# Will this change to a Trainium2 kernel pass its check?

The kernel runs 3 model parts in a row (ditl, santa, persimmon) on the 8 cores of one Trainium2 chip. It is written with Tile and Bass and kept as a source tree under src/, which a build step joins into one file. The check builds it, runs it in the instruction-level simulator with the race detector on, and compares the outputs with a reference. The source before the change passes.

## The change

~~~diff
--- a/src/common/exchange.py
+++ b/src/common/exchange.py
@@ -1,4 +1,6 @@
-from src.common.types import ADD
+from concourse import mybir
+from concourse.replica_groups import get_cc_xor_peer_info
+from src.common.types import CORES
 class Due:
     total = {}
 def _land(cc, slot, inc, wait, acquire, sources=()):
@@ -12,7 +14,12 @@
 def scatter(cc, slot, dst, src, pattern, wait=True, acquire=None, **sizes):
     inc = cc.remote_dma_broadcast_einops(dst, src, remote_sem=cc.sems[slot], rearrange=pattern, sizes=sizes or None)
     _land(cc, slot, inc, wait, dst if acquire is None else acquire)
-def reduce(cc, slot, dst, src, pattern, **sizes):
-    inc = cc.remote_dma_broadcast_einops(dst, src, remote_sem=cc.sems[slot], reduce=pattern, op=ADD, sizes=sizes or None)
-    _land(cc, slot, inc, True, dst, [src])
+def to_core_0(env, cc, slot, dst, src):
+    for arm in env.tc.SwitchCoreId([mybir.EngineType.Pool], n=128):
+        rank = arm.logical % CORES
+        peers = [get_cc_xor_peer_info(arm.logical - rank + r, r, node_id_4=arm.node_id_4) for r in range(CORES)]
+        to = peers[rank]
+        cc.remote_dma(dst[rank], src, remote_sem=cc.sems[slot], pid=to.peer_pid, routing_id=to.peer_routing_id, dma_engine_mask=to.peer_dma_mask)
+        if rank == 0:
+            cc.wait_inc(cc.sems[slot], sum(p.peer_dma_mask.bit_count() for p in peers), acquire=[dst])
 
--- a/src/santa/layer.py
+++ b/src/santa/layer.py
@@ -56,7 +56,7 @@
 def add_up(env, cc, slot, g, nb, which):
     m = env.santa
     y = ffn.add_up(env, m, g, nb, which, env.persimmon.work if g else None)
-    exchange.gather(cc, slot, env.y1[g][nb], y, "R p f -> S R p f")
+    exchange.to_core_0(env, cc, slot, env.y1[g][nb], y)
 def store(env, g, nb):
     cols = slice(nb * 512, (nb + 1) * 512)
     env.nc.sync.dma_start(out=env.outs[1][384 * g : 384 * g + 384, cols].rearrange("(r i) f -> r i f", i=48), in_=env.y1[g][nb])
~~~

## Review

The diff replaces the gather in add_up of src/santa/layer.py by exchange.to_core_0 and deletes reduce from src/common/exchange.py. From the first hunk, in src/common/exchange.py: what do _land, gather and Due do for the count on a slot, and what does the deleted wait acquire?

~~~text
$ cat -n src/common/exchange.py | sed -n '1,40p'
1	from src.common.types import ADD
2	class Due:
3	    total = {}
4	def _land(cc, slot, inc, wait, acquire, sources=()):
5	    key = (id(cc), slot)
6	    Due.total[key] = Due.total.get(key, 0) + inc
7	    if wait:
8	        cc.wait_inc(cc.sems[slot], Due.total.pop(key), acquire=[acquire], acquire_for_writing=list(sources))
9	def gather(cc, slot, dst, src, pattern, wait=True, acquire=None):
10	    inc = cc.remote_dma_broadcast_einops(dst, src, remote_sem=cc.sems[slot], repeat=pattern)
11	    _land(cc, slot, inc, wait, dst if acquire is None else acquire)
12	def scatter(cc, slot, dst, src, pattern, wait=True, acquire=None, **sizes):
13	    inc = cc.remote_dma_broadcast_einops(dst, src, remote_sem=cc.sems[slot], rearrange=pattern, sizes=sizes or None)
14	    _land(cc, slot, inc, wait, dst if acquire is None else acquire)
15	def reduce(cc, slot, dst, src, pattern, **sizes):
16	    inc = cc.remote_dma_broadcast_einops(dst, src, remote_sem=cc.sems[slot], reduce=pattern, op=ADD, sizes=sizes or None)
17	    _land(cc, slot, inc, True, dst, [src])
~~~

Lines 4 to 11 of src/common/exchange.py showed that gather by default calls wait_inc for its slot with dst in acquire, without a core test. In the diff the wait stands under rank == 0. From the hunk in src/santa/layer.py: who calls add_up and store, with which slot, g and nb, and on which cores?

~~~text
$ cat -n src/santa/layer.py | sed -n '44,112p'
44	        ditl.finish(env, cc, 1)
45	        out.run(env, m, x, (at["g_m"], at["b_m"]))
46	        exchange.gather(cc, 0, m.h2s1[:], m.h2[:, 1], "R p k i -> S p R k i")
47	    env.b_up = at["b_up"]
48	    out.add_bias(env, m)
49	    for j in range(3):
50	        persimmon.turn_keys(env, j)
51	    warm.up(env, 14, 7)
52	def down(env, cc, slot, g, nb):
53	    m = env.santa
54	    part = ffn.down(env, m, g, nb)
55	    exchange.scatter(cc, slot, getattr(m, f"z{nb}")[:], part[:], "R (S i) t f -> S (R i) t f", i=16)
56	def add_up(env, cc, slot, g, nb, which):
57	    m = env.santa
58	    y = ffn.add_up(env, m, g, nb, which, env.persimmon.work if g else None)
59	    exchange.gather(cc, slot, env.y1[g][nb], y, "R p f -> S R p f")
60	def store(env, g, nb):
61	    cols = slice(nb * 512, (nb + 1) * 512)
62	    env.nc.sync.dma_start(out=env.outs[1][384 * g : 384 * g + 384, cols].rearrange("(r i) f -> r i f", i=48), in_=env.y1[g][nb])
63	def block_1(env):
64	    tc, m, stream = env.tc, env.santa, env.stream
65	    stream.hold()
66	    weights.down(env)
67	    landing = [m.h2s0[:], m.z0[:], m.z1[:], m.z2[:], m.z3[:], env.y1[1][0:2]]
68	    with tc.collective(replica_groups=ALL, shared_outs=landing, sems=7) as cc:
69	        for part in range(4):
70	            ffn.up(env, m, 1, part, env.b_up, hold_pool=part == 0)
71	            stream.pause()
72	            if part == 0:
73	                exchange.gather(cc, 6, m.h2s0[:], m.h2[:, 0], "R p k i -> S p R k i")
74	        ditl.store(env, (0,))
75	        for nb in range(4):
76	            down(env, cc, nb, 1, nb)
77	            stream.pause()
78	            if nb == 0:
79	                ditl.store(env, (2,))
80	            else:
81	                persimmon.load_projection(env, nb - 1)
82	            if nb > 1:
83	                add_up(env, cc, 2 + nb, 1, nb - 2, nb % 2)
84	def block_0(env):
85	    tc, m, c, stream = env.tc, env.santa, env.persimmon, env.stream
86	    with tc.collective(replica_groups=ALL, shared_outs=[c.hs[:], env.y1[1][2:4], m.z0[:], m.z1[:]], sems=5) as cc:
87	        ffn.up(env, m, 0, 0, env.b_up)
88	        stream.pause()
89	        ditl.store(env, (1, 3))
90	        add_up(env, cc, 1, 1, 2, 1)
91	        add_up(env, cc, 2, 1, 3, 0)
92	        ffn.up(env, m, 0, 1, env.b_up)
93	        stream.pause()
94	        persimmon.load_values(env, (0,))
95	        persimmon.norm(env)
96	        persimmon.share(env, cc, 0)
97	        ffn.up(env, m, 0, 2, env.b_up)
98	        stream.pause()
99	        ffn.up(env, m, 0, 3, env.b_up)
100	        stream.pause()
101	        persimmon.project(env)
102	        persimmon.load_values(env, (1, 2))
103	        persimmon.rotate(env)
104	        down(env, cc, 3, 0, 0)
105	        stream.pause()
106	        persimmon.load_output(env)
107	        store(env, 1, 0)
108	        down(env, cc, 4, 0, 1)
109	        stream.pause()
110	        store(env, 1, 1)
111	        store(env, 1, 2)
112	        persimmon.score(env)
~~~

Lines 82 to 91 of src/santa/layer.py showed add_up on slots 4 and 5 in block_1 and 1 and 2 in block_0; store follows at lines 107 to 111, and those lines did not show on which cores. From env.y1 in the diff: where is y1 allocated, who else reads it, and where else do store, add_up and exchange.reduce occur?

~~~text
$ grep -rnE 'y1\b|store\(|add_up\(|exchange\.(reduce|to_core_0)|import.*ADD|SwitchCoreId|block_[01]\(|CORES|Due' src
src/ditl/layer.py:84:def store(env, parts):
src/ditl/mod.py:2:from src.common.types import ACT, ADD, MUL
src/ditl/ln.py:3:from src.common.types import ACT, ADD, BF16, MUL
src/ditl/qkv.py:3:from src.common.types import ACT, ADD
src/ditl/out.py:3:from src.common.types import ADD, MUL
src/schedule.py:9:    santa.block_1(env)
src/schedule.py:10:    santa.block_0(env)
src/common/norm.py:1:from src.common.types import ADD, MUL, POW, SUB
src/common/consts.py:2:from src.common.types import ADD, AX, BF16, F32, KB, P
src/common/env.py:9:        self.y1 = [self.nc.dram_tensor(f"y1_{g}", [4, 8, 48, 512], BF16) for g in range(2)]
src/common/exchange.py:1:from src.common.types import ADD
src/common/exchange.py:2:class Due:
src/common/exchange.py:6:    Due.total[key] = Due.total.get(key, 0) + inc
src/common/exchange.py:8:        cc.wait_inc(cc.sems[slot], Due.total.pop(key), acquire=[acquire], acquire_for_writing=list(sources))
src/common/types.py:12:CORES = 8
src/common/types.py:13:ALL = [list(range(CORES))]
src/santa/layer.py:56:def add_up(env, cc, slot, g, nb, which):
src/santa/layer.py:58:    y = ffn.add_up(env, m, g, nb, which, env.persimmon.work if g else None)
src/santa/layer.py:59:    exchange.gather(cc, slot, env.y1[g][nb], y, "R p f -> S R p f")
src/santa/layer.py:60:def store(env, g, nb):
src/santa/layer.py:62:    env.nc.sync.dma_start(out=env.outs[1][384 * g : 384 * g + 384, cols].rearrange("(r i) f -> r i f", i=48), in_=env.y1[g][nb])
src/santa/layer.py:63:def block_1(env):
src/santa/layer.py:67:    landing = [m.h2s0[:], m.z0[:], m.z1[:], m.z2[:], m.z3[:], env.y1[1][0:2]]
src/santa/layer.py:74:        ditl.store(env, (0,))
src/santa/layer.py:79:                ditl.store(env, (2,))
src/santa/layer.py:83:                add_up(env, cc, 2 + nb, 1, nb - 2, nb % 2)
src/santa/layer.py:84:def block_0(env):
src/santa/layer.py:86:    with tc.collective(replica_groups=ALL, shared_outs=[c.hs[:], env.y1[1][2:4], m.z0[:], m.z1[:]], sems=5) as cc:
src/santa/layer.py:89:        ditl.store(env, (1, 3))
src/santa/layer.py:90:        add_up(env, cc, 1, 1, 2, 1)
src/santa/layer.py:91:        add_up(env, cc, 2, 1, 3, 0)
src/santa/layer.py:107:        store(env, 1, 0)
src/santa/layer.py:110:        store(env, 1, 1)
src/santa/layer.py:111:        store(env, 1, 2)
src/santa/layer.py:113:    with tc.collective(replica_groups=ALL, shared_outs=[c.mixes[:], c.ys[:], m.z2[:], m.z3[:], env.y1[0][:, :, :, :]], sems=8) as cc:
src/santa/layer.py:116:        store(env, 1, 3)
src/santa/layer.py:119:        add_up(env, cc, 4, 0, 0, 0)
src/santa/layer.py:122:        add_up(env, cc, 5, 0, 1, 1)
src/santa/layer.py:123:        store(env, 0, 0)
src/santa/layer.py:125:        add_up(env, cc, 6, 0, 2, 0)
(57 lines in all)
~~~

The grep showed y1 as dram_tensor at line 9 of src/common/env.py and a third collective at line 113 of src/santa/layer.py with sems=8 and y1[0]; the list stopped at line 125, so uniqueness is not shown. From line 113: which slots, waits and stores follow in that collective?

~~~text
$ cat -n src/santa/layer.py | sed -n '110,150p'
110	        store(env, 1, 1)
111	        store(env, 1, 2)
112	        persimmon.score(env)
113	    with tc.collective(replica_groups=ALL, shared_outs=[c.mixes[:], c.ys[:], m.z2[:], m.z3[:], env.y1[0][:, :, :, :]], sems=8) as cc:
114	        down(env, cc, 2, 0, 2)
115	        stream.pause()
116	        store(env, 1, 3)
117	        persimmon.weigh(env)
118	        persimmon.mix(env, cc, 0)
119	        add_up(env, cc, 4, 0, 0, 0)
120	        down(env, cc, 3, 0, 3)
121	        stream.pause()
122	        add_up(env, cc, 5, 0, 1, 1)
123	        store(env, 0, 0)
124	        persimmon.output(env, cc, 1)
125	        add_up(env, cc, 6, 0, 2, 0)
126	        store(env, 0, 1)
127	        add_up(env, cc, 7, 0, 3, 1)
128	        persimmon.finish(env)
129	        store(env, 0, 2)
130	        store(env, 0, 3)
~~~

The first grep placed y1 in src/common/env.py at line 9 and stores outs[1] in src/santa/layer.py. From the name SwitchCoreId in the diff: where in the libraries is it defined, and where do remote_dma and get_cc_xor_peer_info stand?

~~~text
$ grep -rnE 'def SwitchCoreId|def remote_dma\b|def get_cc_xor_peer_info|def wait_inc|def remote_dma_broadcast_einops|def collective\b|node_id_4' lib/concourse
(library or docs, not printed)
~~~

Lines 113 to 130 of src/santa/layer.py showed slots 4 to 7 used once each and stores in plain calls; the library grep pointed to lib/concourse/replica_groups.py:551 and lib/concourse/bass.py:811. Hazards: the waits for DRAM y1, a miscounted slot, and the source y freed early. Where is remote_dma of the collective described?

~~~text
$ grep -rnE 'remote_dma\(|remote_dma\b|wait_inc|acquire_for_writing|shared_outs' docs
(library or docs, not printed)
~~~

The docs grep pointed to docs/trainium-docs/programming-models/02-tile.md lines 87, 120 and 328 to 329. From env.persimmon.work and env.y1 in the printed add_up: where is work set, and who else uses it?

~~~text
$ grep -rnE '\.work\b|work =|work\[|outs\b|def add_up|y1_|exchange\.(gather|reduce)|def finish|def run\(|cc\.|tc\.collective' src
src/ditl/layer.py:25:    with tc.collective(replica_groups=ALL, shared_outs=landing, sems=6) as cc:
src/ditl/layer.py:31:        exchange.gather(cc, 0, m.z0[:], m.part0[:], "R i f -> S R (i f)")
src/ditl/layer.py:64:        exchange.gather(cc, 4, m.z1[:], m.part1[:], "R i f -> S R (i f)")
src/ditl/layer.py:81:def finish(env, cc, slot):
src/ditl/layer.py:83:    exchange.gather(cc, slot, env.y0_all[:, :, :], m.y[:], "R p f -> S R p f")
src/ditl/layer.py:85:    for p, n, rows in (tokens.all_rows(env.outs[0])[i] for i in parts):
src/ditl/ln.py:7:    ready = norm.normalise(nc, s, m.xn[:], norm.chunks(x), m.work, 2, cfg.EPS, c.minus_half)
src/ditl/ln.py:22:            norm.stats(nc, s, m.x[:, i * 512 : (i + 1) * 512], m.work, i)
src/ditl/ln.py:24:        s.free(s.dve, m.x, m.xn, m.work, c.minus_half)
src/ditl/ln.py:26:        s.free(s.pool, m.work, c.minus_half)
src/ditl/attention.py:52:def run(env, m):
src/ditl/out.py:13:def run(env, m):
src/ditl/out.py:26:            norm.stats(nc, s, m.x1[:, cols], m.work, nb)
src/ditl/out.py:28:        s.free(s.dve, m.tmp, m.x, m.x1, m.gate0, m.work, *a.banks(0))
src/ditl/out.py:34:        s.free(s.dve, m.x1, m.xn, m.work, m.cols, m.h2, *a.banks(2))
src/ditl/out.py:36:        s.free(s.pool, m.work, c.minus_half)
src/ditl/pipeline.py:41:    def run(self, units):
src/main.py:16:def tile_stack_ditl_santa_persimmon_kernel(tc, ins, outs):
src/main.py:19:        env = Env(tc, ins, outs, Arena(nc, stack))
src/schedule.py:4:def run(env):
src/common/norm.py:3:    return s.dve.up(nc.vector.bn_stats(out=work[:, 6 * i : 6 * i + 6], in_=x))
src/common/norm.py:5:    w, at = work[rows], 6 * groups
src/common/groups.py:5:    def run(self, matmuls, *outs):
src/common/groups.py:13:        for engine, count, f in outs:
src/common/env.py:4:    def __init__(self, tc, ins, outs, arena):
src/common/env.py:5:        self.tc, self.nc, self.ins, self.outs, self.arena = tc, tc.nc, ins, outs, arena
src/common/env.py:9:        self.y1 = [self.nc.dram_tensor(f"y1_{g}", [4, 8, 48, 512], BF16) for g in range(2)]
src/common/exchange.py:8:        cc.wait_inc(cc.sems[slot], Due.total.pop(key), acquire=[acquire], acquire_for_writing=list(sources))
src/common/exchange.py:10:    inc = cc.remote_dma_broadcast_einops(dst, src, remote_sem=cc.sems[slot], repeat=pattern)
src/common/exchange.py:13:    inc = cc.remote_dma_broadcast_einops(dst, src, remote_sem=cc.sems[slot], rearrange=pattern, sizes=sizes or None)
src/common/exchange.py:16:    inc = cc.remote_dma_broadcast_einops(dst, src, remote_sem=cc.sems[slot], reduce=pattern, op=ADD, sizes=sizes or None)
src/santa/layer.py:22:    with tc.collective(replica_groups=ALL, shared_outs=[m.xs0[:], m.xs1[:], m.kvs[:], m.mixes[:]], sems=4) as cc:
src/santa/layer.py:23:        exchange.gather(cc, 0, m.xs1[:], m.xt[:, 1], "R p k i -> S p R k i")
src/santa/layer.py:25:        exchange.gather(cc, 2, m.kvs[:], m.kv[:], "R p k t -> S p R k t")
src/santa/layer.py:26:        exchange.gather(cc, 1, m.xs0[:], m.xt[:, 0], "R p k i -> S p R k i")
src/santa/layer.py:43:    with tc.collective(replica_groups=ALL, shared_outs=[env.y0_all[:, :, :], m.h2s1[:]], sems=2) as cc:
src/santa/layer.py:46:        exchange.gather(cc, 0, m.h2s1[:], m.h2[:, 1], "R p k i -> S p R k i")
src/santa/layer.py:56:def add_up(env, cc, slot, g, nb, which):
src/santa/layer.py:58:    y = ffn.add_up(env, m, g, nb, which, env.persimmon.work if g else None)
src/santa/layer.py:59:    exchange.gather(cc, slot, env.y1[g][nb], y, "R p f -> S R p f")
(72 lines in all)
~~~

The list stopped at 40 of 72 lines and did not show where persimmon.work is set; it confirmed env.y1 as one DRAM pair. work in add_up is taken from env.persimmon, which points to src/persimmon; no caller of reduce was printed so far. Does that folder call reduce, and where are work and the collective slots there?

~~~text
$ grep -rnE 'exchange|reduce\(|work\b|y1\b|outs\[' src/persimmon
src/persimmon/layer.py:1:from src.common import exchange
src/persimmon/layer.py:18:    ln.run(env, env.persimmon, (m.y0, m.y1, m.y2, m.y3))
src/persimmon/layer.py:20:    exchange.gather(cc, slot, env.persimmon.hs[:], env.persimmon.h[:], "R p k t -> S p R k t")
src/persimmon/layer.py:35:    exchange.gather(cc, slot, env.persimmon.mixes[:], env.persimmon.mix[:], "R p k t -> S p R k t")
src/persimmon/layer.py:39:    exchange.gather(cc, slot, m.ys[:], m.y[:], "R p f -> S p R f")
src/persimmon/layer.py:41:    env.nc.sync.dma_start(out=env.outs[2][:, :], in_=env.persimmon.ys[:].rearrange("p r f -> p (r f)"))
src/persimmon/plan.py:37:    "work": ([128, 32], F32, A + 8 * KB + 768),
src/persimmon/ln.py:9:        n = norm.normalise(nc, s, m.xn[ROWS], [part[ROWS] for part in x], m.work, 4, cfg.EPS, c.minus_half, ROWS)[-1]
src/persimmon/ln.py:21:        s.free(s.dve, *x, m.xn, m.work, m.t, m.h, m.gb, *a.banks(0))
src/persimmon/ln.py:22:        s.free(s.pool, m.work, c.minus_half)
src/persimmon/scores.py:20:            s.dve.up(nc.vector.tensor_reduce(out=m.s9[:, 8 * j : 8 * j + 8, 0:8], in_=sel.rearrange("p (g k) n -> p g k n", g=8), axis=AX, op=ADD))
src/persimmon/rotate.py:13:        dve(s, nc.vector.tensor_reduce(out=ss, in_=by_head(t2), axis=AX, op=ADD))
src/persimmon/rotate.py:25:        dve(s, nc.vector.tensor_reduce(out=dot, in_=t2[:, 0], axis=AX, op=ADD))
src/persimmon/softmax.py:10:        dve(s, nc.vector.tensor_reduce(out=near[:, 0:24], in_=m.s9[:], axis=AX, op=MAX))
src/persimmon/softmax.py:12:        dve(s, nc.vector.tensor_reduce(out=best[:, 0:2], in_=turned.rearrange("p (n s) -> p n s", n=2), axis=AX, op=MAX))
src/persimmon/out.py:7:    env.nc.sync.dma_start(out=m.xr[:], in_=env.y1[1][bass.ds(env.pid // 2, 1), 7, :, bass.ds(half, 256)].squeeze(0))
~~~

No line under src/persimmon printed so far calls exchange.reduce, and work is placed at line 37 of src/persimmon/plan.py. Line 7 of src/persimmon/out.py, found through y1 from the diff, loads xr from y1[1] at an index from env.pid. Do all cores run that load, and what consumes xr?

~~~text
$ cat -n src/persimmon/out.py | sed -n '1,50p'
1	from concourse import bass
2	from src.common.section import section
3	from src.common.types import ADD
4	from src.persimmon import config as cfg
5	def base(env, m):
6	    half = (env.pid % 2) * 256
7	    env.nc.sync.dma_start(out=m.xr[:], in_=env.y1[1][bass.ds(env.pid // 2, 1), 7, :, bass.ds(half, 256)].squeeze(0))
8	    env.nc.gpsimd.tensor_tensor(out=m.base[:], in0=m.xr[:], in1=m.bo[:], op=ADD)
9	def run(env, m):
10	    nc, a, w = env.nc, env.arena, env.stream.get("c_o")
11	    ps = a.bank(0)[0:48, 0:256]
12	    with section(env, "c_out") as s:
13	        for k in range(cfg.KT):
14	            last = nc.tensor.matmul(ps, m.mixes[:, k // 2, k % 2, :], w[:, k, :], start=k == 0, stop=k == cfg.KT - 1)
15	        nc.vector.wait_ge(s.pe.sem, s.pe.up(last))
16	        s.dve.up(nc.vector.tensor_tensor(out=m.y[:], in0=ps, in1=m.base[:], op=ADD))
17	        s.free(s.pe, m.mixes, w, *a.banks(0))
18	        s.free(s.dve, m.y, m.base, *a.banks(0))
~~~

The hazard is line 7 of src/persimmon/out.py, which indexes y1[1] by env.pid while the diff lands y1 on core 0. From dram_tensor at line 9 of src/common/env.py: what value does the simulator give internal DRAM that nobody wrote, NaN or another fill?

~~~text
$ grep -rnE '(uninit|unwritten|poison|fill|nan).{0,60}(dram|DRAM|hbm|HBM)|(dram|DRAM|hbm|HBM).{0,60}(uninit|unwritten|poison|fill_|[^a-z]nan[^a-z]|NaN)' lib/concourse
(library or docs, not printed)
~~~

Lines 5 to 8 of src/persimmon/out.py have no core branch: xr is loaded from y1[1] and added into base, which line 16 adds into y. The grep pointed to lib/concourse/bass_interp_rust.pyi:1165 on a check for unwritten DRAM reads. What does that file say such a read yields or raises?

~~~text
$ grep -rnE '[Uu]ninit|[Uu]nwritten|[Pp]oison|NaN|nan_|_nan|0xFF|garbage|zero-?fill|never written' lib/concourse/bass_interp_rust.pyi
(library or docs, not printed)
~~~

The file names starts_as_poison at line 1011 for 0xFF, a default check_uninitialized_reads at 453 and 1131, and a finite check at 170 and 1202. From 1131, following unwritten y1: does a DMA read of unwritten DRAM raise as a bad read, or as a non-finite value?

~~~text
$ cat -n lib/concourse/bass_interp_rust.pyi | sed -n '1128,1207p'
(library or docs, not printed)
~~~

Lines 1128 to 1207 of the stub name a check for uninitialized DRAM reads and a finite check, but do not show whether such a read raises as a bad read or as non-finite. The question for the check is what cores other than 0 meet when they read y1. The caller of base, the remote_dma count and the source release of y were not read.

## Verdict

1. The change: line 59 of src/santa/layer.py was a gather, whose call reaches wait_inc on its slot with y1 in acquire, without a core test (lines 8 to 11 of src/common/exchange.py). Now the send goes to core 0, and to_core_0 calls wait_inc under rank == 0.
2. Readers: store (line 62 of src/santa/layer.py) copies y1 to outs[1], called without a core test at lines 107, 110 and 111. Line 7 of src/persimmon/out.py loads xr from y1[1] at pid // 2, row 7; line 8 adds it into base, and line 16 adds base into y.
3. y1 is a plain dram_tensor (line 9 of src/common/env.py), and gather was the delivery for it in add_up. After the change cores with rank above 0 likely hold unwritten y1. This hazard likely fires: the change loses a copy, not merely a wait, so no order elsewhere cures it.
4. Form of failure: the stub has 0xFF poison for some memories (lines 1011 to 1012), which is NaN in BF16, and shadow memories are listed for SBUF and PSUM (lines 1158 to 1160). DRAM likely yields NaN; that y1 starts as poison was not read, so the form stays open.
5. Still open: whether the bit-count sum equals the increments of remote_dma (a larger sum would block core 0), when y may be overwritten after the send, whether Tile accepts a wait inside one arm, and whether reduce has another caller. These are weighed as lesser risks.

Forecast: NaN or inf.

## The check

~~~text
tile_stack_ditl_santa_persimmon.py: 50 modules, 1718 lines
E   concourse.bass_interp.WorkerFailure: Worker process crashed during simulation: 2 (exit code 1), 3 (exit code 1), 4 (exit code 1), 5 (exit code 1), 6 (exit code 1), 7 (exit code 1), 8 (exit code 1)
E   Worker 2 raised bass_rust.NonfiniteError: y1_1 has 12288 nan elements, 100%
E   caused by RuntimeError: in instruction I-4205: OpDebugInfo(OpDebugInfoData { op_name: None, tensorizer_id: None, filename: Some("tile_stack_ditl_santa_persimmon.py"), lineno: Some(936), bass_funcname: Some("persimmon_out__base"), kernel_name: Some("test_tile_stack_ditl_santa_persimmon:timed_kernel"), 
E   (The other workers' errors are in this exception's `raised`, and on stderr.)
1 failed
~~~

## Finding the cause

The result showed that worker 2 raised NonfiniteError for y1_1 in persimmon_out__base, 12288 elements, which answers the open question on the form of failure. From that message: do the other workers in check.log name the same read, or also store?

~~~text
$ grep -rnE 'raised|nan elements|bass_funcname|caused by|assert|mismatch|outs|core_0|Worker 1' check.log
17:RuntimeError: in instruction I-4205: OpDebugInfo(OpDebugInfoData { op_name: None, tensorizer_id: None, filename: Some("tile_stack_ditl_santa_persimmon.py"), lineno: Some(936), bass_funcname: Some("persimmon_out__base"), kernel_name: Some("test_tile_stack_ditl_santa_persimmon:timed_
33:bass_rust.NonfiniteError: y1_1 has 12288 nan elements, 100%
35:RuntimeError: in instruction I-4205: OpDebugInfo(OpDebugInfoData { op_name: None, tensorizer_id: None, filename: Some("tile_stack_ditl_santa_persimmon.py"), lineno: Some(936), bass_funcname: Some("persimmon_out__base"), kernel_name: Some("test_tile_stack_ditl_santa_persimmon:timed_
51:bass_rust.NonfiniteError: y1_1 has 12288 nan elements, 100%
53:RuntimeError: in instruction I-4205: OpDebugInfo(OpDebugInfoData { op_name: None, tensorizer_id: None, filename: Some("tile_stack_ditl_santa_persimmon.py"), lineno: Some(936), bass_funcname: Some("persimmon_out__base"), kernel_name: Some("test_tile_stack_ditl_santa_persimmon:timed_
69:bass_rust.NonfiniteError: y1_1 has 12288 nan elements, 100%
71:RuntimeError: in instruction I-4205: OpDebugInfo(OpDebugInfoData { op_name: None, tensorizer_id: None, filename: Some("tile_stack_ditl_santa_persimmon.py"), lineno: Some(936), bass_funcname: Some("persimmon_out__base"), kernel_name: Some("test_tile_stack_ditl_santa_persimmon:timed_
87:bass_rust.NonfiniteError: y1_1 has 12288 nan elements, 100%
89:RuntimeError: in instruction I-4205: OpDebugInfo(OpDebugInfoData { op_name: None, tensorizer_id: None, filename: Some("tile_stack_ditl_santa_persimmon.py"), lineno: Some(936), bass_funcname: Some("persimmon_out__base"), kernel_name: Some("test_tile_stack_ditl_santa_persimmon:timed_
105:bass_rust.NonfiniteError: y1_1 has 12288 nan elements, 100%
107:RuntimeError: in instruction I-4205: OpDebugInfo(OpDebugInfoData { op_name: None, tensorizer_id: None, filename: Some("tile_stack_ditl_santa_persimmon.py"), lineno: Some(936), bass_funcname: Some("persimmon_out__base"), kernel_name: Some("test_tile_stack_ditl_santa_persimmon:timed
123:bass_rust.NonfiniteError: y1_1 has 12288 nan elements, 100%
125:RuntimeError: in instruction I-4205: OpDebugInfo(OpDebugInfoData { op_name: None, tensorizer_id: None, filename: Some("tile_stack_ditl_santa_persimmon.py"), lineno: Some(936), bass_funcname: Some("persimmon_out__base"), kernel_name: Some("test_tile_stack_ditl_santa_persimmon:timed
141:bass_rust.NonfiniteError: y1_1 has 12288 nan elements, 100%
156:E   Worker 2 raised bass_rust.NonfiniteError: y1_1 has 12288 nan elements, 100%
[cut]
~~~

The function store of src/santa/layer.py has no core branch. From outs in src/common/env.py and src/main.py: how does the source declare outputs and core-dependent code, such as pid?

~~~text
$ grep -rnE 'pid\b|outs\b|SwitchCoreId|If\(|base\(' src
src/ditl/layer.py:10:    for i, (p, n, rows) in enumerate(tokens.own_rows(env.ins["ditl_x"], env.pid)):
src/ditl/layer.py:25:    with tc.collective(replica_groups=ALL, shared_outs=landing, sems=6) as cc:
src/ditl/layer.py:85:    for p, n, rows in (tokens.all_rows(env.outs[0])[i] for i in parts):
src/main.py:16:def tile_stack_ditl_santa_persimmon_kernel(tc, ins, outs):
src/main.py:19:        env = Env(tc, ins, outs, Arena(nc, stack))
src/main.py:21:        env.pid = nc.partition_id([engines.SP, engines.Activation])
src/common/tokens.py:5:def own_rows(x, pid):
src/common/tokens.py:6:    return [(p, n, x[bass.ds(pid * step + t, n), :]) for p, t, n, step in RUNS]
src/common/groups.py:5:    def run(self, matmuls, *outs):
src/common/groups.py:13:        for engine, count, f in outs:
src/common/env.py:4:    def __init__(self, tc, ins, outs, arena):
src/common/env.py:5:        self.tc, self.nc, self.ins, self.outs, self.arena = tc, tc.nc, ins, outs, arena
src/common/env.py:7:        self.stream = self.consts = self.pid = None
src/common/exchange.py:18:    for arm in env.tc.SwitchCoreId([mybir.EngineType.Pool], n=128):
src/common/exchange.py:22:        cc.remote_dma(dst[rank], src, remote_sem=cc.sems[slot], pid=to.peer_pid, routing_id=to.peer_routing_id, dma_engine_mask=to.peer_dma_mask)
src/santa/layer.py:22:    with tc.collective(replica_groups=ALL, shared_outs=[m.xs0[:], m.xs1[:], m.kvs[:], m.mixes[:]], sems=4) as cc:
src/santa/layer.py:43:    with tc.collective(replica_groups=ALL, shared_outs=[env.y0_all[:, :, :], m.h2s1[:]], sems=2) as cc:
src/santa/layer.py:62:    env.nc.sync.dma_start(out=env.outs[1][384 * g : 384 * g + 384, cols].rearrange("(r i) f -> r i f", i=48), in_=env.y1[g][nb])
src/santa/layer.py:68:    with tc.collective(replica_groups=ALL, shared_outs=landing, sems=7) as cc:
src/santa/layer.py:86:    with tc.collective(replica_groups=ALL, shared_outs=[c.hs[:], env.y1[1][2:4], m.z0[:], m.z1[:]], sems=5) as cc:
src/santa/layer.py:113:    with tc.collective(replica_groups=ALL, shared_outs=[c.mixes[:], c.ys[:], m.z2[:], m.z3[:], env.y1[0][:, :, :, :]], sems=8) as cc:
src/persimmon/layer.py:24:    out.base(env, m)
src/persimmon/layer.py:41:    env.nc.sync.dma_start(out=env.outs[2][:, :], in_=env.persimmon.ys[:].rearrange("p r f -> p (r f)"))
src/persimmon/out.py:5:def base(env, m):
src/persimmon/out.py:6:    half = (env.pid % 2) * 256
src/persimmon/out.py:7:    env.nc.sync.dma_start(out=m.xr[:], in_=env.y1[1][bass.ds(env.pid // 2, 1), 7, :, bass.ds(half, 256)].squeeze(0))
~~~

In check.log the lines printed name persimmon_out__base for each crashed worker with 12288 elements, which is 48 times 256 from line 7 of src/persimmon/out.py; a store read is not among them. The grep gave the caller at line 24 of src/persimmon/layer.py. Does that base run before or after the stores in block_0?

~~~text
$ cat -n src/persimmon/layer.py | sed -n '1,60p'
1	from src.common import exchange
2	from src.persimmon import keys, ln, out, plan, prepare, proj, scores, softmax, values, weights
3	from src.persimmon import rotate as turns
4	def load(env):
5	    m = env.persimmon = env.arena.table("c", plan.TABLE)
6	    prepare.load(env, m)
7	    prepare.coefficients(env, m)
8	def turn_keys(env, part):
9	    keys.turn(env, env.persimmon, part)
10	def load_projection(env, i):
11	    weights.projection(env, i)
12	def load_values(env, js):
13	    weights.values(env, js)
14	def load_output(env):
15	    weights.out(env)
16	def norm(env):
17	    m = env.santa
18	    ln.run(env, env.persimmon, (m.y0, m.y1, m.y2, m.y3))
19	def share(env, cc, slot):
20	    exchange.gather(cc, slot, env.persimmon.hs[:], env.persimmon.h[:], "R p k t -> S p R k t")
21	def project(env):
22	    m = env.persimmon
23	    proj.run(env, m)
24	    out.base(env, m)
25	def rotate(env):
26	    turns.run(env, env.persimmon)
27	def score(env):
28	    m = env.persimmon
29	    turns.place(env, m)
30	    scores.run(env, m)
31	    softmax.run(env, m)
32	def weigh(env):
33	    values.run(env, env.persimmon)
34	def mix(env, cc, slot):
35	    exchange.gather(cc, slot, env.persimmon.mixes[:], env.persimmon.mix[:], "R p k t -> S p R k t")
36	def output(env, cc, slot):
37	    m = env.persimmon
38	    out.run(env, m)
39	    exchange.gather(cc, slot, m.ys[:], m.y[:], "R p f -> S p R f")
40	def finish(env):
41	    env.nc.sync.dma_start(out=env.outs[2][:, :], in_=env.persimmon.ys[:].rearrange("p r f -> p (r f)"))
~~~

From the diff's to_core_0: what does the changed src/common/exchange.py hold from line 1 on?

~~~text
$ cat -n src/common/exchange.py | sed -n '1,40p'
1	from concourse import mybir
2	from concourse.replica_groups import get_cc_xor_peer_info
3	from src.common.types import CORES
4	class Due:
5	    total = {}
6	def _land(cc, slot, inc, wait, acquire, sources=()):
7	    key = (id(cc), slot)
8	    Due.total[key] = Due.total.get(key, 0) + inc
9	    if wait:
10	        cc.wait_inc(cc.sems[slot], Due.total.pop(key), acquire=[acquire], acquire_for_writing=list(sources))
11	def gather(cc, slot, dst, src, pattern, wait=True, acquire=None):
12	    inc = cc.remote_dma_broadcast_einops(dst, src, remote_sem=cc.sems[slot], repeat=pattern)
13	    _land(cc, slot, inc, wait, dst if acquire is None else acquire)
14	def scatter(cc, slot, dst, src, pattern, wait=True, acquire=None, **sizes):
15	    inc = cc.remote_dma_broadcast_einops(dst, src, remote_sem=cc.sems[slot], rearrange=pattern, sizes=sizes or None)
16	    _land(cc, slot, inc, wait, dst if acquire is None else acquire)
17	def to_core_0(env, cc, slot, dst, src):
18	    for arm in env.tc.SwitchCoreId([mybir.EngineType.Pool], n=128):
19	        rank = arm.logical % CORES
20	        peers = [get_cc_xor_peer_info(arm.logical - rank + r, r, node_id_4=arm.node_id_4) for r in range(CORES)]
21	        to = peers[rank]
22	        cc.remote_dma(dst[rank], src, remote_sem=cc.sems[slot], pid=to.peer_pid, routing_id=to.peer_routing_id, dma_engine_mask=to.peer_dma_mask)
23	        if rank == 0:
24	            cc.wait_inc(cc.sems[slot], sum(p.peer_dma_mask.bit_count() for p in peers), acquire=[dst])
~~~

Line 24 of src/persimmon/layer.py calls base inside project, at line 101 of src/santa/layer.py, ahead of the stores at 107, 110 and 111, so a store could likely raise next. The stores run on cores that lack y1. What does check.log show of the harness, in particular on which cores the outputs are compared?

~~~text
$ grep -rnE '^E |test_|File |\.py:[0-9]+|core|output' check.log
2:INFO: coresim phase load the stock activation tables: 3.45s wall, 0.70s cpu in this process
3:INFO: coresim shared blob: 0.08GiB/core x 8 cores = 0.63GiB (poisoned at alloc) less 0.32GiB of inputs used in place; top mems: santa_w_o=0.01GiB, ditl_w_up=0.01GiB, ditl_w_down=0.01GiB, santa_w_up=0.00GiB, santa_w_down=0.00GiB, persimmon_v_past=0.00GiB, persimmon_k_past=0.00GiB, out_1=0.00GiB; the run needs 0.4GiB (
4:INFO: coresim phase allocate and poison shared mems (97 mems): 0.67s wall, 4.93s cpu in this process
6:Worker: 1, cores: [0]
7:Worker: 2, cores: [1]
8:Worker: 3, cores: [2]
9:Worker: 4, cores: [3]
10:Worker: 5, cores: [4]
11:Worker: 6, cores: [5]
12:Worker: 7, cores: [6]
13:Worker: 8, cores: [7]
14:INFO: coresim phase fork 8 workers: 0.41s wall, 0.37s cpu in this process
15:INFO: coresim phase copy 0.1 GB of inputs into 8 cores (0.3 GB used in place): 0.05s wall, 0.07s cpu in this process
17:RuntimeError: in instruction I-4205: OpDebugInfo(OpDebugInfoData { op_name: None, tensorizer_id: None, filename: Some("tile_stack_ditl_santa_persimmon.py"), lineno: Some(936), bass_funcname: Some("persimmon_out__base"), kernel_name: Some("test_tile_stack_ditl_santa_persimmon:timed_
35:RuntimeError: in instruction I-4205: OpDebugInfo(OpDebugInfoData { op_name: None, tensorizer_id: None, filename: Some("tile_stack_ditl_santa_persimmon.py"), lineno: Some(936), bass_funcname: Some("persimmon_out__base"), kernel_name: Some("test_tile_stack_ditl_santa_persimmon:timed_
53:RuntimeError: in instruction I-4205: OpDebugInfo(OpDebugInfoData { op_name: None, tensorizer_id: None, filename: Some("tile_stack_ditl_santa_persimmon.py"), lineno: Some(936), bass_funcname: Some("persimmon_out__base"), kernel_name: Some("test_tile_stack_ditl_santa_persimmon:timed_
71:RuntimeError: in instruction I-4205: OpDebugInfo(OpDebugInfoData { op_name: None, tensorizer_id: None, filename: Some("tile_stack_ditl_santa_persimmon.py"), lineno: Some(936), bass_funcname: Some("persimmon_out__base"), kernel_name: Some("test_tile_stack_ditl_santa_persimmon:timed_
89:RuntimeError: in instruction I-4205: OpDebugInfo(OpDebugInfoData { op_name: None, tensorizer_id: None, filename: Some("tile_stack_ditl_santa_persimmon.py"), lineno: Some(936), bass_funcname: Some("persimmon_out__base"), kernel_name: Some("test_tile_stack_ditl_santa_persimmon:timed_
107:RuntimeError: in instruction I-4205: OpDebugInfo(OpDebugInfoData { op_name: None, tensorizer_id: None, filename: Some("tile_stack_ditl_santa_persimmon.py"), lineno: Some(936), bass_funcname: Some("persimmon_out__base"), kernel_name: Some("test_tile_stack_ditl_santa_persimmon:timed
(72 lines in all)
~~~

From SwitchCoreId in src/common/exchange.py at line 18: where in lib/concourse/tile.py does Tile define it?

~~~text
$ grep -rnE 'SwitchCoreId|def If\b|def remote_dma|def wait_inc|def block_collective|arm\.logical|def Switch' lib/concourse/tile.py
(library or docs, not printed)
~~~

The part of check.log that printed showed the base read, not on which cores the outputs are compared, so that stays open. The grep gave wait_inc at line 727 and SwitchCoreId at 2623 of lib/concourse/tile.py. What rules bind an arm that holds an issuing DMA for one core?

~~~text
$ cat -n lib/concourse/tile.py | sed -n '2620,2690p'
(library or docs, not printed)
~~~

From the wait under rank == 0 in to_core_0: what does the wait_inc docstring at 727 say of arms?

~~~text
$ cat -n lib/concourse/tile.py | sed -n '727,800p'
(library or docs, not printed)
~~~

The docstring of wait_inc in lib/concourse/tile.py lets arms announce unequal totals on a slot: the join pads the smaller ones, and a dependent behind the join is held to the greatest of the arms' totals. Still open is whether a DRAM to DRAM store of unwritten bytes raises and on which cores outputs count. What do the docs say of finite checks, DMA reads of poison and compared cores?

~~~text
$ grep -rnE '[Nn]onfinite|require_finite|require_nnan|poison|[Uu]ninitiali|core 0.{0,40}output|output.{0,40}core 0|every core.{0,30}output|DRAM.{0,5}DRAM' docs
(library or docs, not printed)
~~~

From NonfiniteError in the message: where does lib/concourse/bass_interp.py speak of finite checks on DMA sources or of outputs taken from a core?

~~~text
$ grep -rnE 'finite|poison|nnan|[Uu]ninitiali' lib/concourse/bass_interp.py
(library or docs, not printed)
~~~

The log named shared memories poisoned at alloc; the printed docs lines did not show whether an unguarded store of poison raises or which cores' outputs are compared, and both stay open. This run is to find out whether y1[1] on each core cures the named read while y1[0] still goes to core 0.

Workers 2 to 8 are cores 1 to 7. Worker 2 raises NonfiniteError in persimmon_out__base on y1_1: 12288 elements, which is 48 rows times 256 columns of line 7 of src/persimmon/out.py. project calls base at line 24 of src/persimmon/layer.py without a core test, and each core needs row 7 of slice pid // 2 of y1[1]. The four add_up calls of group 1 stand ahead of project, at lines 83, 90 and 91 of src/santa/layer.py, and formerly gathered these rows onto each core. Line 59 of the change calls to_core_0 instead, whose send goes to core 0 alone, so the other cores keep the poison. The patch gathers group 1 again and leaves group 0, which base does not read, on to_core_0.

~~~diff
--- a/src/santa/layer.py
+++ b/src/santa/layer.py
@@ -56,7 +56,10 @@
 def add_up(env, cc, slot, g, nb, which):
     m = env.santa
     y = ffn.add_up(env, m, g, nb, which, env.persimmon.work if g else None)
-    exchange.to_core_0(env, cc, slot, env.y1[g][nb], y)
+    if g:
+        exchange.gather(cc, slot, env.y1[g][nb], y, "R p f -> S R p f")
+    else:
+        exchange.to_core_0(env, cc, slot, env.y1[g][nb], y)
 def store(env, g, nb):
     cols = slice(nb * 512, (nb + 1) * 512)
     env.nc.sync.dma_start(out=env.outs[1][384 * g : 384 * g + 384, cols].rearrange("(r i) f -> r i f", i=48), in_=env.y1[g][nb])
~~~

The read of y1_1 in base should be finite on each core, so that error should disappear. The run likely passes; the main doubt is the unguarded store of y1[0] on cores 1 to 7, which may raise NonfiniteError for y1_0 if the DRAM copy is checked.

~~~text
tile_stack_ditl_santa_persimmon.py: 50 modules, 1721 lines
E   concourse.bass_interp.WorkerFailure: Worker process crashed during simulation: 3 (exit code 1), 4 (exit code 1), 5 (exit code 1), 6 (exit code 1), 7 (exit code 1), 8 (exit code 1)
E   Worker 3 raised bass_rust.NonfiniteError: y1_0 has 196608 nan elements, 100%
E   caused by RuntimeError: in instruction I-4471: OpDebugInfo(OpDebugInfoData { op_name: None, tensorizer_id: None, filename: Some("tile_stack_ditl_santa_persimmon.py"), lineno: Some(1618), bass_funcname: Some("santa_layer__store"), kernel_name: Some("test_tile_stack_ditl_santa_persimmon:timed_kernel"), 
E   (The other workers' errors are in this exception's `raised`, and on stderr.)
1 failed
~~~

The result answered the store question: worker 3 raised NonfiniteError for y1_0 in santa_layer__store, 196608 elements, while the base read no longer appears in the printed message. The compared cores stay open. From store in src/santa/layer.py: which import lines and neighbours does store have?

~~~text
$ cat -n src/santa/layer.py | sed -n '1,68p'
1	from src.common import exchange, warm
2	from src.common.types import ALL
3	from src.ditl import layer as ditl
4	from src.persimmon import layer as persimmon
5	from src.persimmon import weights as persimmon_weights
6	from src.santa import attention, ffn, fold, ln, out, plan, qkv, weights
7	def load(env):
8	    env.santa = env.arena.table("b", plan.TABLE)
9	    env.pack_b = fold.load(env, env.santa)
10	    env.nc.vector.memset(env.santa.mixes[:], 0.0)
11	def early(env):
12	    nc, m = env.nc, env.santa
13	    env.pack_b.turn(nc, env.arena.bank(3), env.consts.ident)
14	    fold.bias(env, m)
15	    weights.out(env, range(4))
16	def attention_half(env):
17	    tc, m, x = env.tc, env.santa, env.ditl.y
18	    warm.up(env, 6, 7)
19	    ln.first(env, m, x)
20	    env.pack_b.out(env.nc, m.cols[:], "b_q", "b_m")
21	    fold.bias_out(env, m)
22	    with tc.collective(replica_groups=ALL, shared_outs=[m.xs0[:], m.xs1[:], m.kvs[:], m.mixes[:]], sems=4) as cc:
23	        exchange.gather(cc, 0, m.xs1[:], m.xt[:, 1], "R p k i -> S p R k i")
24	        qkv.keys_values(env, m)
25	        exchange.gather(cc, 2, m.kvs[:], m.kv[:], "R p k t -> S p R k t")
26	        exchange.gather(cc, 1, m.xs0[:], m.xt[:, 0], "R p k i -> S p R k i")
27	        env.stream.hold()
28	        weights.out(env, range(4, 8))
29	        weights.up(env, (0, 1))
30	        out.load(env, m)
31	        persimmon.load(env)
32	        env.stream.hold()
33	        weights.up(env, (2, 3))
34	        persimmon_weights.keys(env)
35	        warm.up(env, 12, 3)
36	        qkv.queries(env, m)
37	        qkv.order(env, m)
38	        attention.run(env, m)
39	        for g, mix in ((1, m.mix1), (0, m.mix0)):
40	            exchange.scatter(cc, 3, m.mixes[:, :, :, 64 * g : 64 * g + 48], mix[:], "R p h (S i) -> S p R h i", wait=g == 0, acquire=m.mixes[:])
41	    warm.up(env, 20, 3)
42	    at = {name: env.pack_b.at[name][0] for name in env.pack_b.at}
43	    with tc.collective(replica_groups=ALL, shared_outs=[env.y0_all[:, :, :], m.h2s1[:]], sems=2) as cc:
44	        ditl.finish(env, cc, 1)
45	        out.run(env, m, x, (at["g_m"], at["b_m"]))
46	        exchange.gather(cc, 0, m.h2s1[:], m.h2[:, 1], "R p k i -> S p R k i")
47	    env.b_up = at["b_up"]
48	    out.add_bias(env, m)
49	    for j in range(3):
50	        persimmon.turn_keys(env, j)
51	    warm.up(env, 14, 7)
52	def down(env, cc, slot, g, nb):
53	    m = env.santa
54	    part = ffn.down(env, m, g, nb)
55	    exchange.scatter(cc, slot, getattr(m, f"z{nb}")[:], part[:], "R (S i) t f -> S (R i) t f", i=16)
56	def add_up(env, cc, slot, g, nb, which):
57	    m = env.santa
58	    y = ffn.add_up(env, m, g, nb, which, env.persimmon.work if g else None)
59	    if g:
60	        exchange.gather(cc, slot, env.y1[g][nb], y, "R p f -> S R p f")
61	    else:
62	        exchange.to_core_0(env, cc, slot, env.y1[g][nb], y)
63	def store(env, g, nb):
64	    cols = slice(nb * 512, (nb + 1) * 512)
65	    env.nc.sync.dma_start(out=env.outs[1][384 * g : 384 * g + 384, cols].rearrange("(r i) f -> r i f", i=48), in_=env.y1[g][nb])
66	def block_1(env):
67	    tc, m, stream = env.tc, env.santa, env.stream
68	    stream.hold()
~~~

From env.pid and engines in src/main.py, which the grep printed at lines 16 to 21: which names does the entry use for SP, and what does it do with the outputs?

~~~text
$ cat -n src/main.py | sed -n '1,40p'
1	from contextlib import ExitStack
2	from concourse import mybir
3	from src.common.arena import Arena
4	from src.common.env import Env
5	from src.common.stream import Stream
6	from src import schedule
7	EIGHT = ("core_a", "core_b", "hbm")
8	def input_shard_spec():
9	    return {
10	        "ditl_w_mod": (EIGHT, None), "ditl_cond": (None, EIGHT),
11	        "santa_w_q": (None, EIGHT), "santa_b_q": (EIGHT,),
12	        "santa_w_up": (None, EIGHT), "santa_b_up": (EIGHT,), "santa_w_down": (EIGHT, None),
13	        **{f"persimmon_w_{n}": (None, EIGHT) for n in "qkvo"}, **{f"persimmon_b_{n}": (EIGHT,) for n in "qkvo"},
14	        "persimmon_k_past": (None, EIGHT, None, None), "persimmon_v_past": (None, EIGHT, None, None),
15	    }
16	def tile_stack_ditl_santa_persimmon_kernel(tc, ins, outs):
17	    nc, engines = tc.nc, mybir.EngineType
18	    with ExitStack() as stack:
19	        env = Env(tc, ins, outs, Arena(nc, stack))
20	        stack.enter_context(tc.manual_schedule(engines={engines.PE, engines.DVE, engines.Pool, engines.SP}))
21	        env.pid = nc.partition_id([engines.SP, engines.Activation])
22	        env.stream = Stream(env)
23	        schedule.run(env)
~~~

From SwitchCoreId in the docs of Tile: does an HWDGE DMA on SP in an arm meet a restriction?

~~~text
$ grep -rnE 'SwitchCoreId|tc\.If|[Ee]mpty arm|arm' docs/trainium-docs/programming-models/02-tile.md
(library or docs, not printed)
~~~

The import lines and the lines of store are now known, src/main.py uses EngineType.SP and lists no output sharding, and the docs lines did not settle an SP DMA in an arm. Which cores' outputs are compared is still open. This run is to find out whether a group 0 store on core 0 alone is accepted.

Worker 3, core 2, raises NonfiniteError in santa_layer__store: y1_0 has 196608 NaN elements, which is 8 rows times 48 times 512 of one slice of y1 (line 9 of src/common/env.py). Line 65 of src/santa/layer.py copies env.y1[g][nb] to outs[1] without a core test, and line 123 before the first patch calls it for group 0, slice 0. The change sends group 0 to core 0 alone, so on the other cores this copy reads bytes that nothing delivered, still 0xFF poison. The line of the change that set it off is the to_core_0 call in add_up. The patch runs the group 0 copy in the arms of rank 0, as to_core_0 waits in those, and leaves group 1 as it is.

~~~diff
--- a/src/santa/layer.py
+++ b/src/santa/layer.py
@@ -1,5 +1,6 @@
+from concourse import mybir
 from src.common import exchange, warm
-from src.common.types import ALL
+from src.common.types import ALL, CORES
 from src.ditl import layer as ditl
 from src.persimmon import layer as persimmon
 from src.persimmon import weights as persimmon_weights
@@ -62,7 +63,13 @@
         exchange.to_core_0(env, cc, slot, env.y1[g][nb], y)
 def store(env, g, nb):
     cols = slice(nb * 512, (nb + 1) * 512)
-    env.nc.sync.dma_start(out=env.outs[1][384 * g : 384 * g + 384, cols].rearrange("(r i) f -> r i f", i=48), in_=env.y1[g][nb])
+    out = env.outs[1][384 * g : 384 * g + 384, cols].rearrange("(r i) f -> r i f", i=48)
+    if g:
+        env.nc.sync.dma_start(out=out, in_=env.y1[g][nb])
+        return
+    for arm in env.tc.SwitchCoreId([mybir.EngineType.SP], n=128):
+        if arm.logical % CORES == 0:
+            env.nc.sync.dma_start(out=out, in_=env.y1[g][nb])
 def block_1(env):
     tc, m, stream = env.tc, env.santa, env.stream
     stream.hold()
~~~

The reads of y1_0 on cores 1 to 7 should be gone, so NonfiniteError in store should not return. The run likely passes if the check compares outs[1] of core 0; if it compares other cores too, unwritten rows of group 0 should show as a mismatch or NaN.

~~~text
tile_stack_ditl_santa_persimmon.py: 50 modules, 1728 lines
Relative error of output 0 in the simulator: 2.339e-03
Relative error of output 1 in the simulator: 4.617e-03
Relative error of output 2 in the simulator: 4.890e-03
1 passed
~~~

The fix was run again with one part left out at a time (lines of the changed kernel):
- src/santa/layer.py:1: not needed, the check passes without it.
- src/santa/layer.py:2: needed; without it: E   NameError: name 'CORES' is not defined
- src/santa/layer.py:59: needed; without it: E   concourse.bass_interp.WorkerFailure: Worker process crashed during simulation: 2 (exit code 1), 3 (exit code 1), 4 (exit code 1), 5 (exit code 1), 6 (exit code 1), 7 (exit code 1), 8 (exit code 1)
- src/santa/layer.py:62: needed; without it: E   concourse.bass_interp.WorkerFailure: Worker process crashed during simulation: 2 (exit code 1), 3 (exit code 1), 5 (exit code 1), 6 (exit code 1), 8 (exit code 1)

What is left of the fix, which passes:

~~~diff
--- a/src/santa/layer.py
+++ b/src/santa/layer.py
@@ -1,5 +1,5 @@
 from src.common import exchange, warm
-from src.common.types import ALL
+from src.common.types import ALL, CORES
 from src.ditl import layer as ditl
 from src.persimmon import layer as persimmon
 from src.persimmon import weights as persimmon_weights
@@ -56,10 +56,19 @@
 def add_up(env, cc, slot, g, nb, which):
     m = env.santa
     y = ffn.add_up(env, m, g, nb, which, env.persimmon.work if g else None)
-    exchange.to_core_0(env, cc, slot, env.y1[g][nb], y)
+    if g:
+        exchange.gather(cc, slot, env.y1[g][nb], y, "R p f -> S R p f")
+    else:
+        exchange.to_core_0(env, cc, slot, env.y1[g][nb], y)
 def store(env, g, nb):
     cols = slice(nb * 512, (nb + 1) * 512)
-    env.nc.sync.dma_start(out=env.outs[1][384 * g : 384 * g + 384, cols].rearrange("(r i) f -> r i f", i=48), in_=env.y1[g][nb])
+    out = env.outs[1][384 * g : 384 * g + 384, cols].rearrange("(r i) f -> r i f", i=48)
+    if g:
+        env.nc.sync.dma_start(out=out, in_=env.y1[g][nb])
+        return
+    for arm in env.tc.SwitchCoreId([mybir.EngineType.SP], n=128):
+        if arm.logical % CORES == 0:
+            env.nc.sync.dma_start(out=out, in_=env.y1[g][nb])
 def block_1(env):
     tc, m, stream = env.tc, env.santa, env.stream
     stream.hold()
~~~

## Why

The change replaced the gather in add_up of src/santa/layer.py by to_core_0, which sends each slice of y1 to core 0 alone, while base in src/persimmon/out.py and store still read y1 without a core test. The first run raised NonfiniteError for y1_1 in persimmon_out__base on worker 2, core 1. With group 1 gathered again and the group 0 store kept to core 0, the check passed; with either part left out, workers crashed.

The first try slipped in leaving the group 0 store on every core: it reads y1[0], still sent to core 0 alone, and worker 3 raised NonfiniteError for y1_0 in santa_layer__store.

In these runs reads of y1 failed on cores to which the slice was not sent, while the source before the change and the version that passed sent each slice to every core that read it.

Read before the verdict: src/common/exchange.py:1-40, src/santa/layer.py:44-112, src/santa/layer.py:110-150, src/persimmon/out.py:1-50, lib/concourse/bass_interp_rust.pyi:1128-1207.
